# Will this change to a Trainium2 kernel pass its check?

The kernel runs 3 model parts in a row (internlm, longf, tinymoe) on the 8 cores of one Trainium2 chip. It is written with Tile and Bass and kept as a source tree under src/, which a build step joins into one file. The check builds it, runs it in the instruction-level simulator with the race detector on, and compares the outputs with a reference. The source before the change passes.

## The change

~~~diff
--- a/src/internlm/config.py
+++ b/src/internlm/config.py
@@ -9,9 +9,9 @@
 RANGES = ((0, 384), (768, 640))
 BLOCKS = 8
 STEPS = ((0, 3, 0), (3, 6, 1), (6, 8, 1))
-LOAD_X = (0, 1, 9, 12, 13)
-LOAD_GAIN = 2
-LOAD_W = (5, 8)
+LOAD_X = (0, 8, 9, 12, 13)
+LOAD_GAIN = 1
+LOAD_W = (4, 7)
 LOAD_SIN = 11
 LOAD_XO = 17
 LOADS = 18
--- a/src/internlm/plan.py
+++ b/src/internlm/plan.py
@@ -25,7 +25,7 @@
     by_tile = lambda n: ins["internlm_" + n].rearrange("(i p) e -> p i e", p=128)
     gain = (t.gain, ins["internlm_g_a"].rearrange("(p c) -> p c", c=CHUNKS))
     turn = [(t.cs[:, 0], by_tile("cos")), (t.cs[:, 1], by_tile("sin"))]
-    stream.small(nc, k.ring, 0, [*x[0:2], gain, *w, x[2], *turn, *x[3:5]])
+    stream.small(nc, k.ring, 0, [x[0], gain, *w, *x[1:3], *turn, *x[3:5]])
     for j in range(LOAD_XO - 3, LOAD_XO + 1):
         nc.sync.wait_ge(k.ring[j % stream.RING], 16 * (j // stream.RING))
     for arm in nc.sync.switch_core_id(n=IDS):
--- a/src/order/attention.py
+++ b/src/order/attention.py
@@ -14,8 +14,9 @@
     k.here = k.nc.sync.partition_id() == 0
 def pe(k):
     turn.pe(k, 0)
+    project.pe(k, 0, 0, 12)
     turn.pe(k, 1)
-    project.pe(k, 0, 0, 16)
+    project.pe(k, 0, 12, 16)
     project.pe(k, 1, 0, 8)
     turn.pe(k, 2)
     project.pe(k, 1, 8, 16)
--- a/src/order/experts.py
+++ b/src/order/experts.py
@@ -2,7 +2,7 @@
 from src.longf import finish
 from src.tinymoe import down, enter, experts, plan, reduce
 def sp(k):
-    plan.load_pieces(k, 7, 15)
+    plan.load_pieces(k, 6, 15)
 def pe(k):
     enter.spread_pe(k)
     for e in range(5):
--- a/src/order/mlp.py
+++ b/src/order/mlp.py
@@ -6,7 +6,7 @@
 from src.tinymoe import plan as mplan
 def sp(k):
     plan.load_down(k)
-    mplan.load_pieces(k, 3, 7)
+    mplan.load_pieces(k, 3, 6)
     enter.sent_sp(k)
 def pe(k):
     gates.pe(k)
--- a/src/tinymoe/plan.py
+++ b/src/tinymoe/plan.py
@@ -3,7 +3,7 @@
 from src.common.routes import SIXTEEN
 from src.common.types import BF, F32
 from src.internlm.config import TILES
-from src.longf.config import HEADS, MATES
+from src.longf.config import MATES
 from src.tinymoe.config import BIG_PIECES, CHUNKS, LOAD_GATES, PIECES, WIDTH
 PLACES = {
     "h": (R1 + 41600, (128, 3, 12, 32), BF), "y2": (R2 + 28288, (96, 1536), BF), "part": (R2 + 3712, (96, 1536), F32),
@@ -16,7 +16,7 @@
 LOCAL = "gp gq rq xs hp hw hr hs mg mu sl sb hd dw yy pd pa su".split()
 REMOTE = ["x5r", "x6r", "x7r"]
 SENT = ["x5s", "x6s", "x7s"]
-EARLY = 7
+EARLY = 6
 def room(k, j):
     s = k.s
     if j == 0:
@@ -25,14 +25,12 @@
         return [(s.x2s, SIXTEEN * (4 + 2 * 3))]
     if j == 2:
         return [(s.lk, 2), (s.lq, 2)]
-    if j == 3:
-        return [(s.oo, 3), (s.x3s, SIXTEEN * 4 * HEADS)]
-    if j < 6:
-        return [(s.x4s, SIXTEEN * MATES)]
-    if j == 6:
-        return [(s.lo, 1), (s.up, 3), (s.dn, 2), (s.x4bs, SIXTEEN * 2 * MATES)]
+    if j < 5:
+        return [(s.oo, 3), (s.x4s, SIXTEEN * MATES)]
+    if j == 5:
+        return [(s.x4bs, SIXTEEN * 2 * MATES)]
     if j < 9:
-        return []
+        return [(s.lo, 1), (s.up, 3), (s.dn, 2)]
     return [(s.mg, 1), (s.mu, 1), (s.mg, 2), (s.mu, 2), (s.dw, 1), (s.mg, 3)][j - 9 : j - 8]
 def load_small(k):
     stream.small(k.nc, k.ring, LOAD_GATES, [(k.t.gt, k.ins["tinymoe_gates"][:]), (k.t.gm, k.ins["tinymoe_g_m"].rearrange("(p c) -> p c", c=CHUNKS))])
~~~

## Review

The diff rewrites the guards in room() of src/tinymoe/plan.py, drops x3s for piece 3, and moves lo, up and dn waits from piece 6 to pieces 6 to 8. Which bytes do PLACES and the piece tiles take, and how does load_pieces use room() and EARLY?

~~~text
$ cat -n src/tinymoe/plan.py | sed -n '1,75p'
1	from src.common import stream
2	from src.common.arena import R1, R2, R4, SLOTS
3	from src.common.routes import SIXTEEN
4	from src.common.types import BF, F32
5	from src.internlm.config import TILES
6	from src.longf.config import HEADS, MATES
7	from src.tinymoe.config import BIG_PIECES, CHUNKS, LOAD_GATES, PIECES, WIDTH
8	PLACES = {
9	    "h": (R1 + 41600, (128, 3, 12, 32), BF), "y2": (R2 + 28288, (96, 1536), BF), "part": (R2 + 3712, (96, 1536), F32),
10	    "sg": (R2 + 19072, (128, 2, 4, 96), F32), "hid3": (R2 + 12928, (128, 2, 4, 96), BF), "s1": (R2 + 35200, (96, 4, 192), F32),
11	    "got": (R4, (96, 8, 192), F32), "gm": (R4 + 6400, (128, 12), BF), "gt": (R4 + 6432, (96, 5), BF),
12	    "gtf": (R4 + 6464, (96, 5), F32), "gb": (R4 + 6496, (128, 5, 96), F32), "xn": (R4 + 8416, (128, 384), BF), "hown": (R4 + 9184, (64, 12, 32), BF), "hx": (R1 + 14464, (64, 3, 12, 32), BF),
13	    "tb": (R4 + 9952, (96, 192), BF), "diag": (R2 + 3712, (96, 5, 96), BF),
14	    **{f"piece{j}": (SLOTS[j % len(SLOTS)], (128, 4, 1536) if kind == "down" else (128, 12, 512), BF) for j, (kind, _) in enumerate(PIECES)},
15	}
16	LOCAL = "gp gq rq xs hp hw hr hs mg mu sl sb hd dw yy pd pa su".split()
17	REMOTE = ["x5r", "x6r", "x7r"]
18	SENT = ["x5s", "x6s", "x7s"]
19	EARLY = 7
20	def room(k, j):
21	    s = k.s
22	    if j == 0:
23	        return [(s.tx, 2 * TILES), (s.sq, 3 * TILES), (s.acc, TILES)]
24	    if j == 1:
25	        return [(s.x2s, SIXTEEN * (4 + 2 * 3))]
26	    if j == 2:
27	        return [(s.lk, 2), (s.lq, 2)]
28	    if j == 3:
29	        return [(s.oo, 3), (s.x3s, SIXTEEN * 4 * HEADS)]
30	    if j < 6:
31	        return [(s.x4s, SIXTEEN * MATES)]
32	    if j == 6:
33	        return [(s.lo, 1), (s.up, 3), (s.dn, 2), (s.x4bs, SIXTEEN * 2 * MATES)]
34	    if j < 9:
35	        return []
36	    return [(s.mg, 1), (s.mu, 1), (s.mg, 2), (s.mu, 2), (s.dw, 1), (s.mg, 3)][j - 9 : j - 8]
37	def load_small(k):
38	    stream.small(k.nc, k.ring, LOAD_GATES, [(k.t.gt, k.ins["tinymoe_gates"][:]), (k.t.gm, k.ins["tinymoe_g_m"].rearrange("(p c) -> p c", c=CHUNKS))])
39	def load_pieces(k, lo, hi):
40	    for j in range(lo, hi):
41	        kind, e = PIECES[j]
42	        dst, src = getattr(k.t, f"piece{j}"), k.ins["tinymoe_w_" + kind][e]
43	        if kind == "down":
44	            src = src.rearrange("(f p) n -> p f n", p=128)
45	            if j < EARLY:
46	                parts = [(dst[:, :, lo : lo + 512], src[:, :, lo : lo + 512]) for lo in range(0, WIDTH, 512)]
47	            else:
48	                parts = [(dst[:, f], src[:, f]) for f in (slice(0, 2), slice(2, 3), slice(3, 4))]
49	        else:
50	            src = src.rearrange("(p c) n -> p c n", c=CHUNKS)
51	            of = lambda ap, c: ap.rearrange("p (a b) n -> p b a n", b=3)[:, c] if j < EARLY else ap[:, 4 * c : 4 * c + 4]
52	            parts = [(of(dst, c), of(src, c)) for c in range(3)]
53	        stream.large(k.nc, k.big, BIG_PIECES[j], [(parts, room(k, j))])
~~~

PLACES puts each piece j at SLOTS[j % len(SLOTS)], imported from src.common.arena, and EARLY also picks how a piece is split into three parts. Which byte ranges do SLOTS and R1, R2 and R4 have, so that the old tenants of slots 3 to 8 can be found?

~~~text
$ cat -n src/common/arena.py | sed -n '1,40p'
1	from src.common.types import BF, F32
2	CONST = 16512
3	R1 = CONST + 3136
4	R2 = R1 + 43904
5	R4 = R2 + 41504
6	A = R4 + 10336
7	PIECE = 12288
8	B = A + 3 * PIECE
9	C = B + 37888
10	assert C + 3 * PIECE <= 229344
11	SLOTS = [zone + n * PIECE for zone in (A, B, C) for n in range(3)]
12	BANKS = {
13	    0: "x transposed (chunks 0..7); internlm output, blocks 0..2; scores of longf unit 12; longf output and down; expert sum",
14	    1: "x transposed (chunks 8..15); q/k transposed of tiles 3, 4; weights of unit 9; scores of longf unit 13; internlm output, blocks 3..7; longf down; expert sum",
15	    2: "q/k/v, even tiles; scores of unit 9; longf k of tile 1; weights of odd longf units; longf up; y0 turned back; expert sum",
16	    3: "q/k/v, odd tiles; scores of unit 9; longf q/v of tile 1; mix of odd longf units; longf up; y0 of tile 0 turned back; gate, even",
17	    4: "q/k transposed of tiles 0..2, weights of a unit transposed; x1 transposed; norms; up, even",
18	    5: "scores, even units (unit 8 takes 5 and 6); longf k of tile 0; longf up; gate, odd",
19	    6: "scores, odd units; longf q/v of tile 0; longf down; up, odd",
20	    7: "mix of a unit; gates of the expert layer; longf down; rows of the expert layer (5 and 6 too)",
21	}
22	class Places:
23	    def __init__(self, tensors):
24	        self.tensors, self.used = tensors, set()
25	    def __getattr__(self, name):
26	        self.used.add(name)
27	        return self.tensors[name]
28	def place(nc, places):
29	    return Places({n: nc.alloc_sbuf_tensor_at(n, list(shape), dtype, offset=at)[:] for n, (at, shape, dtype) in places.items()})
30	def banks(nc):
31	    every = nc.alloc_psum_tensor("banks", [128, 8, 512], F32)
32	    return [every[:, b] for b in range(8)], [every[:, b].bitcast(BF) for b in range(8)], every[:]
~~~

SLOTS has nine entries: three each from A, B and C of arena.py, with A + 3 * 12288 = B, so pieces 3 to 5 take B and 6 to 8 take C. Which other files place tensors from the zones A, B or C, or name the BIG counts?

~~~text
$ grep -rnE '\b[ABC] \+ |\([ABC], |import .*\b[ABC]\b|arena import|BIG_PIECES|BIG_|\bk\.big\b|load_pieces|load_down|load_up' src
src/tinymoe/down.py:2:from src.tinymoe.config import BIG_PIECES, BLOCKS, EXPERTS, HALF, PIECES, TOKENS
src/tinymoe/down.py:6:    pe.wait_ge(k.big[BIG_PIECES[j] % BIG], 16 * PARTS * (BIG_PIECES[j] // BIG + 1))
src/tinymoe/experts.py:3:from src.tinymoe.config import BIG_PIECES, BLOCKS, CHUNKS, PIECES, SOURCES, TOKENS
src/tinymoe/experts.py:15:    pe.wait_ge(k.big[BIG_PIECES[j] % BIG], 16 * PARTS * (BIG_PIECES[j] // BIG + 1))
src/tinymoe/config.py:13:BIG_PIECES = (5, 6, 8, *range(10, 22))
src/tinymoe/plan.py:2:from src.common.arena import R1, R2, R4, SLOTS
src/tinymoe/plan.py:7:from src.tinymoe.config import BIG_PIECES, CHUNKS, LOAD_GATES, PIECES, WIDTH
src/tinymoe/plan.py:39:def load_pieces(k, lo, hi):
src/tinymoe/plan.py:53:        stream.large(k.nc, k.big, BIG_PIECES[j], [(parts, room(k, j))])
src/main.py:32:    k.ring, k.big = stream.semaphores(tc)
src/internlm/config.py:18:BIG_O = (0, 1, 2, 3)
src/internlm/output.py:3:from src.internlm.config import BIG_O, CHUNKS, FIRST, GROUP, LOAD_XO, OWN, STEPS, TILES, UNITS, block
src/internlm/output.py:12:        for j in BIG_O:
src/internlm/output.py:13:            pe.wait_ge(k.big[j % BIG], 16 * PARTS * (j // BIG + 1))
src/internlm/plan.py:2:from src.common.arena import A, B, R1, R4
src/internlm/plan.py:5:from src.internlm.config import BIG_O, CHUNKS, FIRST, LOAD_XO, TILES, columns_of, tile_of
src/internlm/plan.py:14:    "x": (A, (128, 5, 2048), BF), "wq": (A + 20480, (128, 16, 256), BF), "wk": (A + 28672, (128, 16, 128), BF), "wv": (A + 32768, (128, 16, 128), BF),
src/internlm/plan.py:15:    "wo": (B, (128, 16, 1024), BF), "mixT": (B + 32768, (128, 8, 2, 160), BF),
src/internlm/plan.py:40:        for j in BIG_O:
src/internlm/plan.py:43:                nc.sync.dma_start(k.t.wo[:, 4 * j : 4 * j + 4, b : b + m], src[:, 4 * j : 4 * j + 4, a : a + m]).then_inc(k.big[j % stream.BIG], 16)
src/common/arena.py:8:B = A + 3 * PIECE
src/common/arena.py:9:C = B + 37888
src/common/arena.py:10:assert C + 3 * PIECE <= 229344
src/common/arena.py:11:SLOTS = [zone + n * PIECE for zone in (A, B, C) for n in range(3)]
src/common/consts.py:3:from src.common.arena import CONST
src/order/experts.py:5:    plan.load_pieces(k, 7, 15)
src/order/longf.py:45:    mplan.load_pieces(k, 1, 2)
src/order/longf.py:46:    plan.load_up(k)
src/order/longf.py:47:    mplan.load_pieces(k, 2, 3)
src/order/mlp.py:8:    plan.load_down(k)
src/order/mlp.py:9:    mplan.load_pieces(k, 3, 7)
src/order/attention.py:13:    mplan.load_pieces(k, 0, 1)
src/longf/config.py:16:BIG_O, BIG_UP, BIG_DOWN = 4, 7, 9
src/longf/output.py:5:from src.longf.config import BIG_O, CHUNKS, FIRST_UNIT, HALF, HEADS, LOAD_BO, LOAD_VEC, OWNERS, UNITS
src/longf/output.py:9:    pe.wait_ge(k.big[BIG_O % BIG], 16 * PARTS * (BIG_O // BIG + 1))
src/longf/mlp.py:5:from src.longf.config import BIG_DOWN, BIG_UP, CHUNKS, FIRST_UNIT, HALF, HIDDEN, LOAD_BDOWN, LOAD_BUP, MATES, UNITS
src/longf/mlp.py:28:        pe.wait_ge(k.big[BIG_UP % BIG], 16 * PARTS * (BIG_UP // BIG + 1))
src/longf/mlp.py:55:            pe.wait_ge(k.big[BIG_DOWN % BIG], 16 * PARTS * (BIG_DOWN // BIG + 1))
src/longf/plan.py:2:from src.common.arena import C, R1, R2
src/longf/plan.py:6:from src.longf.config import BIG_DOWN, BIG_O, BIG_UP, HALF, HEADS, LOAD_QKV
(49 lines in all)
~~~

Zone A holds internlm x and wq, wk, wv; zone B holds wo and mixT; src/longf/plan.py imports C, R1 and R2. Which longf tensors lie in C under pieces 6 to 8?

~~~text
$ cat -n src/longf/plan.py | sed -n '1,60p'
1	from src.common import stream
2	from src.common.arena import C, R1, R2
3	from src.common.routes import SIXTEEN
4	from src.common.types import BF, F32
5	from src.internlm.config import LOADS as BEFORE
6	from src.longf.config import BIG_DOWN, BIG_O, BIG_UP, HALF, HEADS, LOAD_QKV
7	PLACES = {
8	    "q": (R2, (128, 2, 256), BF), "kk": (R2 + 1024, (128, 2, 384), BF), "vv": (R2 + 2560, (128, 3, 192), BF),
9	    "lx": (R2 + 3712, (128, 2, 2, 3, 128), BF), "lown": (R2 + 8320, (128, 2, 3, 64), BF), "lmix": (R2 + 9088, (64, 3, 256), BF),
10	    "mixo": (R2 + 10624, (128, 6, 64), BF), "tmp": (R2 + 11392, (128, 384), F32), "x1": (R2 + 12928, (128, 384), F32),
11	    "x1b": (R2 + 14464, (128, 384), BF), "x1T": (R2 + 15232, (128, 3, 2, 64), BF), "xg": (R2 + 16000, (128, 4, 3, 2, 64), BF), "hid": (R2 + 19072, (128, 6, 256), BF),
12	    "part2": (R2 + 22144, (128, 2, 768), BF), "got2": (R2 + 28288, (128, 4, 384), BF), "sum2": (R2 + 31360, (128, 2, 384), F32),
13	    "y1b": (R2 + 34432, (128, 384), BF), "rows": (R2 + 35200, (128, 1536), BF), "vec": (R2 + 38272, (128, 4, 384), BF),
14	    "bqk": (R2 + 41344, (128, 4), BF), "bqf": (R2 + 41376, (128, 4), F32), "bn": (R2 + 41408, (128, 6), F32), "mv": (R2 + 41440, (128, 2), F32),
15	    "ln": (R2 + 41472, (128, 8), F32),
16	    "wq2": (C, (128, 6, 192), BF), "wk2": (C + 2304, (128, 6, 192), BF), "wv2": (C + 4608, (128, 6, 192), BF), "wo2": (C + 6912, (128, 6, 768), BF),
17	    "wu": (C + 16128, (128, 6, 768), BF), "wd": (C + 25344, (128, 6, 768), BF), "y1": (R2 + 22144, (128, 8, 384), BF),
18	}
19	LOCAL = "bl bb lk lq ld la lo st pr rs ct xb xf xt xv up ge dn dc dd zz yb".split()
20	REMOTE = ["x2r0", "x2r1", "x2o", "x2h", "x3r", "x4r", "x4b", "y1c", "y1r"]
21	SENT = ["x2s", "x2hs", "x3s", "x4s", "x4bs", "y1cs", "y1s"]
22	def load_heads(k):
23	    by_chunk = lambda n: k.ins["longf_" + n].rearrange("(h p c) n -> p h c n", h=2, c=3)
24	    loads = [(dst.rearrange("p (h c) n -> p h c n", h=2), by_chunk(n)) for dst, n in ((k.t.wq2, "w_q"), (k.t.wk2, "w_k"), (k.t.wv2, "w_v"))]
25	    stream.small(k.nc, k.ring, BEFORE, loads)
26	def load_biases(k):
27	    t, get = k.t, lambda n: k.ins["longf_" + n]
28	    loads = [
29	        (t.bqk[:, 0:1], get("b_q")[0:128].unsqueeze(1)), (t.bqk[:, 1:2], get("b_k")[0:128].unsqueeze(1)),
30	        (t.bqk[0:64, 2:3], get("b_q")[128:192].unsqueeze(1)), (t.bqk[64:128, 2:3], get("b_k")[128:192].unsqueeze(1)),
31	        (t.rows[64:65, 0:192], get("b_v")[:].unsqueeze(0)),
32	    ]
33	    for dst, src in loads:
34	        k.nc.scalar.dma_start(dst, src).then_inc(k.s.bl, 16)
35	def load_small(k):
36	    t, ins = k.t, k.ins
37	    row = lambda n, lo, hi: ins["longf_" + n][lo:hi].unsqueeze(0)
38	    loads = [(t.rows[0:1, 768:1536], row("b_o", 0, 768))]
39	    for j, n in enumerate(("g_a", "b_a", "g_m", "b_m")):
40	        loads += [(t.vec[64 * h : 64 * h + 64, j], row(n, HALF * h, HALF * h + HALF).to_broadcast([64, HALF])) for h in range(2)]
41	    loads += [(t.rows[0:1, 0:768], row("b_up", 0, 768)), (t.rows[32:33, 0:768], row("b_down", 0, 768))]
42	    stream.small(k.nc, k.ring, LOAD_QKV + 1, loads)
43	def load_big(k, j, dst, name, credits):
44	    src = k.ins["longf_" + name].rearrange("(c p) n -> p c n", p=128)
45	    stream.large(k.nc, k.big, j, [([(dst[:, c : c + 2], src[:, c : c + 2]) for c in (0, 2, 4)], credits)])
46	def load_output(k):
47	    load_big(k, BIG_O, k.t.wo2, "w_o", [])
48	def load_up(k):
49	    load_big(k, BIG_UP, k.t.wu, "w_up", [(k.s.lk, 2), (k.s.lq, 2)])
50	def load_down(k):
51	    load_big(k, BIG_DOWN, k.t.wd, "w_down", [(k.s.x3s, SIXTEEN * 4 * HEADS)])
~~~

In C, wq2, wk2, wv2 and wo2 fill 0 to 16128, wu 16128 to 25344, wd 25344 to 34560, so piece 6 overwrites the first four, piece 7 wo2 and wu, piece 8 wu and wd. Hazards: ring parity of the reordered loads, big counts, lost x3s, C overwritten early, sync blocking. How do small and large reuse semaphores?

~~~text
$ cat -n src/common/stream.py | sed -n '1,40p'
1	RING, BIG, PARTS = 16, 4, 3
2	def semaphores(tc):
3	    return [tc.alloc_semaphore(f"ring{n}") for n in range(RING)], [tc.alloc_semaphore(f"big{n}") for n in range(BIG)]
4	def small(nc, ring, first, loads):
5	    for j, (dst, src) in enumerate(loads, first):
6	        if j >= RING:
7	            nc.sync.wait_ge(ring[j % RING], 16 * (j // RING))
8	        nc.sync.dma_start(dst, src).then_inc(ring[j % RING], 16)
9	def large(nc, big, first, loads):
10	    for j, (parts, credits) in enumerate(loads, first):
11	        assert len(parts) == PARTS
12	        if j >= BIG:
13	            nc.sync.wait_ge(big[j % BIG], 16 * PARTS * (j // BIG))
14	        for sem, value in credits:
15	            nc.sync.wait_ge(sem, value)
16	        for dst, src in parts:
17	            nc.sync.dma_start(dst, src).then_inc(big[j % BIG], 16)
~~~

small waits ring[j % 16] only for j >= 16; large waits the former use of big[j % 4], then the credits, on sync in order. Old indexes 2 and 9 leave 6 loads for w, so w is now 2 to 7. How does project.py use LOAD_W and chunk bounds when 12 chunks precede turn.pe(k, 1)?

~~~text
$ cat -n src/internlm/project.py | sed -n '1,50p'
1	from src.common.stream import RING
2	from src.common.types import ACT, ALU
3	from src.internlm.config import CHUNKS, LOAD_SIN, LOAD_W
4	QKV = (("wq", 0, 256), ("wk", 256, 384), ("wv", 384, 512))
5	def pe(k, i, lo, hi):
6	    pe, t, acc = k.nc.tensor, k.t, k.bank[2 + i % 2]
7	    if lo == 0 and i >= 2:
8	        pe.wait_ge(k.s.rp, i - 1)
9	        pe.wait_ge(k.s.ve, i - 1)
10	    for c in range(lo, hi):
11	        if c % 8 == 0:
12	            pe.wait_ge(k.s.xe, 2 * i + c // 8 + 1)
13	        if c % 8 == 0 and i == 0:
14	            for j in range(LOAD_W[c // 8] - 2, LOAD_W[c // 8] + 1):
15	                pe.wait_ge(k.ring[j % RING], 16 * (j // RING + 1))
16	        for n, (w, a, b) in enumerate(QKV):
17	            last = pe.matmul(acc[:, a:b], t.hT[:, i % 2, c], getattr(t, w)[:, c], start=c == 0 and n == 0, stop=c == CHUNKS - 1, skip_group_check=True)
18	    if hi == CHUNKS:
19	        last.then_inc(k.s.acc, 1)
20	def products_dve(k, i):
21	    dve, t = k.nc.vector, k.t
22	    if i == 0:
23	        for j in (LOAD_SIN - 1, LOAD_SIN):
24	            dve.wait_ge(k.ring[j % RING], 16 * (j // RING + 1))
25	    if i >= 2:
26	        dve.wait_ge(k.s.ra, i - 1)
27	    dve.wait_ge(k.s.sq, 3 * i + 3)
28	    dve.wait_ge(k.s.acc, i + 1)
29	    heads = k.bank[2 + i % 2][:, 0:384].rearrange("t (h e) -> t h e", h=3)
30	    lo, hi = heads[:, :, 0:64], heads[:, :, 64:128]
31	    cos, sin = (t.cs[:, n, i].unsqueeze(1).to_broadcast([128, 3, 64]) for n in range(2))
32	    for n, (part, turn) in enumerate(((lo, cos), (hi, sin), (hi, cos), (lo, sin))):
33	        last = dve.scalar_tensor_tensor(t.rot[:, i % 2, n], part, t.rms[:, i : i + 1], turn, ALU.mult, ALU.mult)
34	    last.then_inc(k.s.rp, 1)
35	def sums(k, i, engine):
36	    t = k.t
37	    if i >= 2:
38	        engine.wait_ge(k.s.kt, i - 1)
39	    engine.wait_ge(k.s.rp, i + 1)
40	    rot, qk = t.rot[:, i % 2], t.qk[:, i % 2]
41	    engine.tensor_tensor(qk[:, :, 0:64], rot[:, 0], rot[:, 1], ALU.subtract)
42	    engine.tensor_tensor(qk[:, :, 64:128], rot[:, 2], rot[:, 3], ALU.add).then_inc(k.s.ra, 1)
43	def value_act(k, i):
44	    a, t = k.nc.scalar, k.t
45	    a.wait_ge(k.s.sq, 3 * i + 3)
46	    a.wait_ge(k.s.rp, i + 1)
47	    a.activation(t.v[:, i], k.bank[2 + i % 2][:, 384:512], ACT.Copy, scale=t.rms[:, i : i + 1]).then_inc(k.s.ve, 1)
~~~

For tile 0, project.pe takes LOAD_W minus 2 to LOAD_W at chunk 0 and again at chunk 8, waits xe at 1 and 2, and adds acc only when hi equals CHUNKS. In every file, who increments and who waits on the counts xe, tx, sq, acc, lo, up, dn, oo, x3s, x4s and x4bs named by the diff, project.py or room()?

~~~text
$ grep -rnE 's\.(xe|tx|sq|acc|lo|dn|oo|x3s|x4s|x4bs)\b|s\.up\b|LOAD_X\b|LOAD_GAIN|EARLY' src
src/tinymoe/reduce.py:8:        k.nc.vector.wait_ge(k.s.x3s, SIXTEEN * 4 * HEADS)
src/tinymoe/reduce.py:12:    k.nc.scalar.wait_ge(k.s.x3s, SIXTEEN * 4 * HEADS)
src/tinymoe/config.py:10:LOAD_GATES, LOAD_GAIN = FIRST + BEFORE, FIRST + BEFORE + 1
src/tinymoe/plan.py:19:EARLY = 7
src/tinymoe/plan.py:23:        return [(s.tx, 2 * TILES), (s.sq, 3 * TILES), (s.acc, TILES)]
src/tinymoe/plan.py:29:        return [(s.oo, 3), (s.x3s, SIXTEEN * 4 * HEADS)]
src/tinymoe/plan.py:31:        return [(s.x4s, SIXTEEN * MATES)]
src/tinymoe/plan.py:33:        return [(s.lo, 1), (s.up, 3), (s.dn, 2), (s.x4bs, SIXTEEN * 2 * MATES)]
src/tinymoe/plan.py:45:            if j < EARLY:
src/tinymoe/plan.py:51:            of = lambda ap, c: ap.rearrange("p (a b) n -> p b a n", b=3)[:, c] if j < EARLY else ap[:, 4 * c : 4 * c + 4]
src/tinymoe/enter.py:6:from src.tinymoe.config import CHUNKS, HALF, LOAD_GAIN, ROWS, SOURCES
src/tinymoe/enter.py:58:    dve.wait_ge(k.ring[LOAD_GAIN % RING], 16 * (LOAD_GAIN // RING + 1))
src/internlm/turn.py:3:from src.internlm.config import CHUNKS, LOAD_GAIN, LOAD_X
src/internlm/turn.py:5:    pe, t, j = k.nc.tensor, k.t, LOAD_X[i]
src/internlm/turn.py:12:            pe.wait_ge(k.s.xe, 2 * (i - 1) + b + 1)
src/internlm/turn.py:15:        last.then_inc(k.s.tx, 1)
src/internlm/turn.py:19:        dve.wait_ge(k.ring[LOAD_GAIN % RING], 16 * (LOAD_GAIN // RING + 1))
src/internlm/turn.py:21:        dve.wait_ge(k.s.acc, i - 1)
src/internlm/turn.py:22:    dve.wait_ge(k.s.tx, 2 * i + b + 1)
src/internlm/turn.py:24:    dve.tensor_tensor(t.hT[:, i % 2, 8 * b : 8 * b + 8], k.bank16[b].rearrange("p (c t) -> p c t", c=8), gain, ALU.mult).then_inc(k.s.xe, 1)
src/internlm/norm.py:4:from src.internlm.config import LOAD_X, WIDTH
src/internlm/norm.py:6:    a, t, sq, j = k.nc.scalar, k.t, k.s.sq, LOAD_X[i]
src/internlm/config.py:12:LOAD_X = (0, 1, 9, 12, 13)
src/internlm/config.py:13:LOAD_GAIN = 2
src/internlm/output.py:14:        pe.wait_ge(s.xe, 2 * TILES)
src/internlm/output.py:31:        last.then_inc(k.s.oo, 1)
src/internlm/output.py:34:    dve.wait_ge(k.s.oo, n + 1)
src/internlm/project.py:12:            pe.wait_ge(k.s.xe, 2 * i + c // 8 + 1)
src/internlm/project.py:19:        last.then_inc(k.s.acc, 1)
src/internlm/project.py:27:    dve.wait_ge(k.s.sq, 3 * i + 3)
src/internlm/project.py:28:    dve.wait_ge(k.s.acc, i + 1)
src/internlm/project.py:45:    a.wait_ge(k.s.sq, 3 * i + 3)
src/internlm/heads.py:10:        pe.wait_ge(k.s.xe, 2 * TILES)
src/longf/parts.py:7:    k.nc.vector.wait_ge(k.s.dn, 1)
src/longf/parts.py:10:    k.nc.scalar.wait_ge(k.s.dn, 2)
src/longf/parts.py:20:                send(g, to_near(arm, peer), t.got2[64 * h : 64 * h + 64, me % MATES], t.part2[rows, tile, HALF * h : HALF * h + HALF], s.x4b, s.x4bs)
src/longf/output.py:23:    last.then_inc(s.lo, 1)
src/longf/output.py:30:    dve.wait_ge(s.lo, 1)
src/longf/mlp.py:23:            send(g, to_near(arm, peer), t.xg[:, me % MATES].rearrange("p c h t -> p (c h t)"), t.x1T.rearrange("p c h t -> p (c h t)"), s.x4r, s.x4s)
src/longf/mlp.py:40:    last.then_inc(s.up, 1)
(47 lines in all)
~~~

turn.pe waits xe 2 * (i - 1) + b + 1; turn.dve adds xe, and from line 21 waits acc i - 1; room's lo, up and dn are raised on longf lines. The listing cut off at 40 of 47 lines. On which engines and in what order do turn, norm and project run around the moved project.pe(k, 0, 0, 12)?

~~~text
$ cat -n src/order/attention.py | sed -n '1,75p'
1	from src.common import consts, warm
2	from src.internlm import attend, gather, heads, norm, output, plan, project, turn
3	from src.longf import handover
4	from src.longf import plan as lplan
5	from src.tinymoe import plan as mplan
6	def sp(k):
7	    plan.load(k)
8	    lplan.load_heads(k)
9	    plan.load_output(k)
10	    lplan.load_output(k)
11	    lplan.load_small(k)
12	    mplan.load_small(k)
13	    mplan.load_pieces(k, 0, 1)
14	    k.here = k.nc.sync.partition_id() == 0
15	def pe(k):
16	    turn.pe(k, 0)
17	    turn.pe(k, 1)
18	    project.pe(k, 0, 0, 16)
19	    project.pe(k, 1, 0, 8)
20	    turn.pe(k, 2)
21	    project.pe(k, 1, 8, 16)
22	    for i in range(2, 5):
23	        u = 2 * (i - 2)
24	        project.pe(k, i, 0, 3)
25	        if u:
26	            attend.mix_pe(k, u - 1)
27	        heads.pe(k, i - 2)
28	        project.pe(k, i, 3, 8)
29	        attend.scores_pe(k, u)
30	        attend.scores_pe(k, u + 1)
31	        if i < 4:
32	            turn.pe(k, i + 1)
33	        project.pe(k, i, 8, 12)
34	        if i == 4:
35	            heads.pe(k, 3)
36	        attend.turn_pe(k, u)
37	        project.pe(k, i, 12, 16)
38	        attend.mix_pe(k, u)
39	        attend.turn_pe(k, u + 1)
40	    attend.scores_pe(k, 6)
41	    attend.scores_pe(k, 7)
42	    attend.mix_pe(k, 5)
43	    heads.pe(k, 4)
44	    attend.turn_pe(k, 6)
45	    attend.scores_pe(k, 8)
46	    attend.scores_pe(k, 9)
47	    attend.mix_pe(k, 6)
48	    attend.turn_pe(k, 7)
49	    warm.pe(k, 2, 0)
50	    attend.mix_pe(k, 7)
51	    warm.pe(k, 3, 0)
52	    attend.turn_pe(k, 8)
53	    attend.turn_pe(k, 9)
54	    warm.pe(k, 3, 0)
55	    attend.mix_pe(k, 8)
56	    warm.pe(k, 3, 0)
57	    attend.mix_pe(k, 9)
58	    output.begin_pe(k, 0)
59	    for b in range(3):
60	        output.block_pe(k, 0, b)
61	def act(k):
62	    lplan.load_biases(k)
63	    k.nc.scalar.preload_act_table_set("natural_log_exp_and_others")
64	    norm.act(k, 0)
65	    norm.act(k, 1)
66	    norm.act(k, 2)
67	    project.value_act(k, 0)
68	    for i in range(2, 5):
69	        u = 2 * (i - 2)
70	        heads.act(k, i - 2)
71	        project.value_act(k, i - 1)
72	        if i < 4:
73	            norm.act(k, i + 1)
74	        attend.exp_act(k, u)
75	        attend.exp_act(k, u + 1)
~~~

PE runs turn 0 and turn 1, then project 0, and act runs norm 0, 1, 2; those lines do not show the DVE order. Does DVE finish both halves of turn 0 before anything that needs turn 1, and what does sent_sp, named in src/order/mlp.py's hunk, put on sync before piece 6?

~~~text
$ grep -rnE 'turn\.dve|sent_sp|products_dve|nc\.sync\b|sync\.(wait|dma|sem|drain)|SENT\b|for x in range|w = \[' src
src/tinymoe/layer.py:47:            nc.sync.dma_start(w[n], ins["tinymoe_w_" + n][e].rearrange(pat, **({"c": NC} if n != "down" else {"p": 128})))
src/tinymoe/plan.py:18:SENT = ["x5s", "x6s", "x7s"]
src/tinymoe/enter.py:36:def sent_sp(k):
src/tinymoe/enter.py:37:    for arm in k.nc.sync.switch_core_id(n=IDS):
src/tinymoe/enter.py:39:            k.nc.sync.wait_ge(k.s.x5s, EIGHT * CORES)
src/tinymoe/enter.py:41:            k.nc.sync.wait_ge(k.s.yb, 1)
src/main.py:23:            k.nc.sync.nop().then_inc(begun, 1)
src/main.py:37:    sems |= {n: tc.alloc_semaphore(n) for n in internlm.LOCAL + longf.LOCAL + tinymoe.LOCAL + internlm.SENT + longf.SENT + tinymoe.SENT}
src/main.py:46:            last = nc.sync.dma_start(out, src, cond=k.here)
src/internlm/layer.py:12:        nc.sync.dma_start(w[:, :, lo : lo + n], ins["internlm_" + src].rearrange("(p c) n -> p c n", c=NC))
src/internlm/layer.py:20:        nc.sync.dma_start(xt[:], x[128 * i : 128 * i + 128, :])
src/internlm/layer.py:88:    nc.sync.dma_start(wo[:], ins["internlm_w_o"].rearrange("(c p) n -> p c n", p=128))
src/internlm/layer.py:94:    nc.sync.dma_start(xo[:], ins["internlm_x"][:, k.bass.ds(k.pid * 256, 256)].rearrange("(i p) n -> p i n", p=128))
src/internlm/project.py:20:def products_dve(k, i):
src/internlm/plan.py:19:SENT = ["x1s", "y0s"]
src/internlm/plan.py:24:    w = [(dst[:, 8 * h : 8 * h + 8], by_chunk(n)[:, 8 * h : 8 * h + 8]) for h in range(2) for dst, n in ((t.wq, "w_q"), (t.wk, "w_k"), (t.wv, "w_v"))]
src/internlm/plan.py:30:        nc.sync.wait_ge(k.ring[j % stream.RING], 16 * (j // stream.RING))
src/internlm/plan.py:31:    for arm in nc.sync.switch_core_id(n=IDS):
src/internlm/plan.py:36:            nc.sync.dma_start(dst, src).then_inc(k.ring[j % stream.RING], 16)
src/internlm/plan.py:39:    for arm in nc.sync.switch_core_id(n=IDS):
src/internlm/plan.py:43:                nc.sync.dma_start(k.t.wo[:, 4 * j : 4 * j + 4, b : b + m], src[:, 4 * j : 4 * j + 4, a : a + m]).then_inc(k.big[j % stream.BIG], 16)
src/internlm/deliver.py:32:    sp, s = k.nc.sync, k.s
src/common/stream.py:7:            nc.sync.wait_ge(ring[j % RING], 16 * (j // RING))
src/common/stream.py:8:        nc.sync.dma_start(dst, src).then_inc(ring[j % RING], 16)
src/common/stream.py:13:            nc.sync.wait_ge(big[j % BIG], 16 * PARTS * (j // BIG))
src/common/stream.py:15:            nc.sync.wait_ge(sem, value)
src/common/stream.py:17:            nc.sync.dma_start(dst, src).then_inc(big[j % BIG], 16)
src/order/mlp.py:10:    enter.sent_sp(k)
src/order/attention.py:14:    k.here = k.nc.sync.partition_id() == 0
src/order/attention.py:93:            turn.dve(k, i, b)
src/order/attention.py:94:    project.products_dve(k, 0)
src/order/attention.py:95:    turn.dve(k, 2, 0)
src/order/attention.py:96:    turn.dve(k, 2, 1)
src/order/attention.py:99:        project.products_dve(k, i - 1)
src/order/attention.py:105:            turn.dve(k, i + 1, 0)
src/order/attention.py:108:            turn.dve(k, i + 1, 1)
src/order/attention.py:111:    project.products_dve(k, 4)
src/longf/layer.py:25:        nc.sync.dma_start(w[n][:], ins["longf_w_" + n].rearrange("(c p) n -> p c n", p=128))
src/longf/layer.py:28:        nc.sync.dma_start(bq[:, 0, j : j + 1], ins["longf_b_" + n][0:128].unsqueeze(1))
src/longf/layer.py:29:        nc.sync.dma_start(bq[0:64, 1, j : j + 1], ins["longf_b_" + n][128:192].unsqueeze(1))
(46 lines in all)
~~~

plan.py line 24 makes w half by half, three loads each: 2 to 4, then 5 to 7; enter.py lines 36 to 41 hold x5s and yb waits. DVE's loop head above attention.py line 93 was not shown. Which banks and waits does turn.py use while project 0 stands open in bank 2?

~~~text
$ cat -n src/internlm/turn.py | sed -n '1,30p'
1	from src.common.stream import RING
2	from src.common.types import ALU
3	from src.internlm.config import CHUNKS, LOAD_GAIN, LOAD_X
4	def pe(k, i):
5	    pe, t, j = k.nc.tensor, k.t, LOAD_X[i]
6	    if i == 0:
7	        pe.wait_ge(k.s.idl, 16)
8	    pe.wait_ge(k.ring[j % RING], 16 * (j // RING + 1))
9	    chunks = t.x[:, i].rearrange("t (p c) -> t c p", c=CHUNKS)
10	    for b in range(2):
11	        if i >= 1:
12	            pe.wait_ge(k.s.xe, 2 * (i - 1) + b + 1)
13	        for c in range(8):
14	            last = pe.transpose(k.bank16[b][:, 128 * c : 128 * c + 128], chunks[:, 8 * b + c], t.ident)
15	        last.then_inc(k.s.tx, 1)
16	def dve(k, i, b):
17	    dve, t = k.nc.vector, k.t
18	    if i == 0 and b == 0:
19	        dve.wait_ge(k.ring[LOAD_GAIN % RING], 16 * (LOAD_GAIN // RING + 1))
20	    if i >= 2:
21	        dve.wait_ge(k.s.acc, i - 1)
22	    dve.wait_ge(k.s.tx, 2 * i + b + 1)
23	    gain = t.gain[:, 8 * b : 8 * b + 8].unsqueeze(2).to_broadcast([128, 8, 128])
24	    dve.tensor_tensor(t.hT[:, i % 2, 8 * b : 8 * b + 8], k.bank16[b].rearrange("p (c t) -> p c t", c=8), gain, ALU.mult).then_inc(k.s.xe, 1)
~~~

plan.py line 24 settles the w order, and line 93 of src/order/attention.py lies in a loop whose head has not been printed. Does that loop serve both halves of turn 0 before turn 1, so that project 0 at chunk 8 gets xe 2 without a PE step that now comes later?

~~~text
$ cat -n src/order/attention.py | sed -n '76,125p'
76	        if i == 4:
77	            heads.act(k, 3)
78	        attend.turned_act(k, u)
79	        attend.turned_act(k, u + 1)
80	    attend.exp_act(k, 6)
81	    heads.act(k, 4)
82	    project.value_act(k, 4)
83	    attend.exp_act(k, 7)
84	    attend.turned_act(k, 6)
85	    attend.turned_act(k, 7)
86	    attend.exp_act(k, 8)
87	    attend.exp_act(k, 9)
88	    attend.turned_act(k, 8)
89	    attend.turned_act(k, 9)
90	def dve(k):
91	    for i in range(2):
92	        for b in range(2):
93	            turn.dve(k, i, b)
94	    project.products_dve(k, 0)
95	    turn.dve(k, 2, 0)
96	    turn.dve(k, 2, 1)
97	    for i in range(2, 5):
98	        u = 2 * (i - 2)
99	        project.products_dve(k, i - 1)
100	        if u:
101	            attend.mixed_dve(k, u - 1)
102	        attend.max_dve(k, u)
103	        attend.max_dve(k, u + 1)
104	        if i < 4:
105	            turn.dve(k, i + 1, 0)
106	        attend.weigh_dve(k, u)
107	        if i < 4:
108	            turn.dve(k, i + 1, 1)
109	        attend.weigh_dve(k, u + 1)
110	        attend.mixed_dve(k, u)
111	    project.products_dve(k, 4)
112	    attend.max_dve(k, 6)
113	    attend.max_dve(k, 7)
114	    attend.mixed_dve(k, 5)
115	    attend.weigh_dve(k, 6)
116	    attend.weigh_dve(k, 7)
117	    attend.mixed_dve(k, 6)
118	    attend.max_dve(k, 8)
119	    attend.max_dve(k, 9)
120	    attend.mixed_dve(k, 7)
121	    attend.weigh_dve(k, 8)
122	    attend.weigh_dve(k, 9)
123	    attend.mixed_dve(k, 8)
124	    attend.mixed_dve(k, 9)
125	    output.dve(k, 0)
~~~

The loop head is i then b, so DVE makes both halves of turn 0 first, and turn.py writes banks 0 and 1 while project 0 uses bank 2. What do the arms of sent_sp hold sync for, now that piece 6 comes after them, and can their counts depend on piece 6?

~~~text
$ cat -n src/tinymoe/enter.py | sed -n '8,66p'
8	    k.nc.scalar.wait_ge(k.s.yb, 1)
9	    k.nc.scalar.activation(k.t.xn, k.t.y1b, ACT.Square, accum_out=k.t.ln[:, 4:5]).then_inc(k.s.rq, 1)
10	def pair_pe(k):
11	    k.nc.tensor.wait_ge(k.s.rq, 1)
12	    k.nc.tensor.wait_ge(k.s.yb, 1)
13	    k.nc.tensor.matmul(k.bank[4][:, 388:389], k.t.pair, k.t.ln[:, 4:5], start=True, stop=True).then_inc(k.s.rq, 1)
14	def rms_act(k):
15	    a, t, rq = k.nc.scalar, k.t, k.s.rq
16	    a.wait_ge(rq, 2)
17	    a.activation(t.ln[:, 5:6], k.bank[4][:, 388:389], ACT.Ln, scale=1.0 / HALF, bias=t.eps6).then_inc(rq, 1)
18	    a.wait_ge(rq, 3)
19	    a.activation(t.ln[:, 6:7], t.ln[:, 5:6], ACT.Exp, scale=-0.5).then_inc(rq, 1)
20	def scale_dve(k):
21	    k.nc.vector.wait_ge(k.s.rq, 4)
22	    k.nc.vector.tensor_scalar(k.t.xn, k.t.y1b, k.t.ln[:, 6:7], None, ALU.mult).then_inc(k.s.xs, 1)
23	def pick_pe(k):
24	    pe, t = k.nc.tensor, k.t
25	    pe.wait_ge(k.s.dd, 1)
26	    pe.wait_ge(k.s.xs, 1)
27	    columns = t.xn.rearrange("r (q c) -> r c q", c=CHUNKS)
28	    for c in range(CHUNKS):
29	        for h in range(2):
30	            out = k.bank[7][32 * h : 32 * h + 32, ROWS * c : ROWS * c + ROWS]
31	            last = pe.matmul(out, columns[:, c], t.pick[:, ROWS * h : ROWS * h + ROWS], start=True, stop=True, skip_group_check=True)
32	    last.then_inc(k.s.hp, 1)
33	def picked_dve(k):
34	    k.nc.vector.wait_ge(k.s.hp, 1)
35	    k.nc.vector.tensor_copy(k.t.hown.rearrange("p c t -> p (c t)"), k.bank[7][0:64, 0 : ROWS * CHUNKS]).then_inc(k.s.hw, 1)
36	def sent_sp(k):
37	    for arm in k.nc.sync.switch_core_id(n=IDS):
38	        if rank(arm) < SOURCES:
39	            k.nc.sync.wait_ge(k.s.x5s, EIGHT * CORES)
40	        else:
41	            k.nc.sync.wait_ge(k.s.yb, 1)
42	def pool(k):
43	    g, t, s = k.nc.gpsimd, k.t, k.s
44	    for arm in g.switch_core_id(n=IDS):
45	        g.wait_ge(s.hw, 1)
46	        for peer in order(rank(arm)) if rank(arm) < SOURCES else ():
47	            send(g, to_any(arm, peer), t.hx[:, rank(arm)], t.hown, s.x5r, s.x5s)
48	def spread_pe(k):
49	    pe, t, s = k.nc.tensor, k.t, k.s
50	    pe.wait_ge(s.con, REP)
51	    pe.wait_ge(s.ge, 3)
52	    pe.wait_ge(s.hw, 1)
53	    pe.wait_ge(s.x5r, EIGHT * SOURCES)
54	    for r in range(SOURCES):
55	        pe.matmul(k.bank[5 + r][:, 0 : ROWS * CHUNKS], t.rep[0:64, :], t.hx[:, r], start=True, stop=True).then_inc(s.hr, 1)
56	def gain_dve(k):
57	    dve, t = k.nc.vector, k.t
58	    dve.wait_ge(k.ring[LOAD_GAIN % RING], 16 * (LOAD_GAIN // RING + 1))
59	    for r in range(SOURCES):
60	        dve.wait_ge(k.s.hr, r + 1)
61	        rows = k.bank[5 + r][:, 0 : ROWS * CHUNKS].rearrange("p (c t) -> p c t", c=CHUNKS)
62	        dve.tensor_tensor(t.h[:, r], rows, t.gm.unsqueeze(2).to_broadcast([128, CHUNKS, ROWS]), ALU.mult).then_inc(k.s.hs, 1)
~~~

enter.py lines 36 to 47 show sent_sp waiting x5s or yb; x5s rises on sends that follow hw, hp and xs, and the printed lines name no piece there. Open: the lines that raise dn, x4s and x4bs were only partly shown.

## Verdict

1. The change reorders the internlm loads, runs 12 chunks of project 0 before turn 1, and moves piece 6 and the piece guards.
2. Ring: plan.py line 24 gives six w loads, so x0 is 0, gain 1, w 2 to 7, x1 8, x2 9. LOAD_W (4, 7) waits 2 to 4 and 5 to 7 in project.py line 14; LOAD_X and LOAD_GAIN match.
3. PE order: attention.py lines 91 to 93 serve both halves of turn 0 first, so xe reaches 2 without turn 1. turn.py writes banks 0 and 1, project 0 bank 2; acc still rises at hi 16, which turn 2 awaits.
4. Zone B, pieces 3 to 5: oo 3 still precedes each on sync. The dropped x3s is awaited earlier by load_down (longf/plan.py line 51). x4s now precedes piece 3, x4bs piece 5.
5. Zone C, pieces 6 to 8 over wq2 to wd: lo 1, up 3, dn 2 still precede piece 6, now at j 6 to 8.
6. Split: EARLY 6 changes the parts of piece 6; readers await all three parts (experts.py line 15, down.py line 6).
7. Weightiest risk: sync blocking in sent_sp before piece 6. x5s and yb show no dependence on a piece. The increments of dn, x4s and x4bs were only partly read, so that chain is open, but a cycle is unlikely.

Forecast: passes.

## The check

~~~text
tile_stack_internlm_longf_tinymoe.py: 42 modules, 1550 lines
Relative error of output 0 in the simulator: 3.439e-03
Relative error of output 1 in the simulator: 5.692e-03
Relative error of output 2 in the simulator: 6.728e-03
1 passed
~~~

## What the pass rests on

The check printed 1 passed, with errors of at most 6.728e-03. Before the change turn.pe(k, 1) waited xe 1 and 2 ahead of project 0, so lines 11 and 12 of project.py were covered there. Does the kernel fail when tile 0 alone loses that xe wait?

Line 12 of src/internlm/project.py guards hT[:, 0]: turn.dve writes each half and adds xe, and project.pe reads it on PE. In the old order turn.pe(k, 1) stood ahead of project 0 and waited xe 1 and 2 itself. Now the first 12 chunks of project 0 precede turn 1, so line 12 orders these reads. Without it for tile 0 the ring waits cover loads of w, not the DVE writes, so the PE reads and DVE writes of hT are unordered, likely a data race.

~~~diff
--- a/src/internlm/project.py
+++ b/src/internlm/project.py
@@ -8,7 +8,7 @@
         pe.wait_ge(k.s.rp, i - 1)
         pe.wait_ge(k.s.ve, i - 1)
     for c in range(lo, hi):
-        if c % 8 == 0:
+        if c % 8 == 0 and i > 0:
             pe.wait_ge(k.s.xe, 2 * i + c // 8 + 1)
         if c % 8 == 0 and i == 0:
             for j in range(LOAD_W[c // 8] - 2, LOAD_W[c // 8] + 1):
~~~

Data race: the build should succeed, then the race detector likely raises RaceCondition in the simulator on hT, between a DVE write in turn.dve at line 24 and a PE matmul read in project.pe at line 17.

~~~text
tile_stack_internlm_longf_tinymoe.py: 42 modules, 1550 lines
E   concourse.bass_interp.WorkerRaceCondition: Worker process crashed during simulation: 1 (exit code 1), 2 (exit code 1), 3 (exit code 1), 4 (exit code 1), 5 (exit code 1), 6 (exit code 1), 7 (exit code 1), 8 (exit code 1)
E   Worker 1 raised bass_rust.RaceCondition: Single-core race (core 0)
E   READ(timed_kernel/hT_117) without proper synchronization with prior op WRITE(timed_kernel/hT_117) which is DVE instruction #1, but this READ is only synchronized with DVE instructions through #0.
E   Prior Instruction I-11433 : DVE TensorTensor wait:S[tx]>=1 out=[dt.bfloat16@timed_kernel/hT_117_set:[[4096, 128], [1, 1024]]] in=[dt.bfloat16@banks_set:[[8192, 128], [1, 1024]], dt.bfloat16@timed_kernel/gain_107_set:[[16, 128], [1, 8], [0, 128]]] op=AluOpType.mult  update:S[xe]++1 layer=timed_kernel
E   Current Instruction I-10718 :  PE Matmult wait:S[ring4]>=16 out=[dt.float32@banks_set+1024:[[4096, 128], [1, 256]]] in=[dt.bfloat16@timed_kernel/wq_130_set:[[4096, 128], [1, 256]], dt.bfloat16@timed_kernel/hT_117_set:[[4096, 128], [1, 128]]] start_tensor_calc=True stop_tensor_calc=False tile_size=(128, 128) tile_position=(0, 0)  layer=timed_kernel
E   Prior WRITE AP: PhysicalAccessPattern(ap=[[4096, 128], [1, 1024]], offset=0, dtype=dt.bfloat16, dynamic_ap_info=None, memref='timed_kernel/hT_117', memsetref='timed_kernel/hT_117_set', shape_register=None, bass_ap=None)
E   Current READ AP: PhysicalAccessPattern(ap=[[4096, 128], [1, 128]], offset=0, dtype=dt.bfloat16, dynamic_ap_info=None, memref='timed_kernel/hT_117', memsetref='timed_kernel/hT_117_set', shape_register=None, bass_ap=None)
E   Shadow view of prior WRITE:55
E   Shadow view of current READ:65
E   Prior Instruction Traceback:
E     File "test_sim_stack_internlm_longf_tinymoe.py", line 1161, in test_tile_stack_internlm_longf_tinymoe
E       _rtest()
E     File "test_sim_stack_internlm_longf_tinymoe.py", line 867, in test_tile_stack_internlm_longf_tinymoe
E       _ret = tile_stack_internlm_longf_tinymoe_kernel(tc, ins, outs)
E     File "src/main.py:41, in tile_stack_internlm_longf_tinymoe_kernel
E       section(k, name, programs, begun and getattr(k.s, begun), {n: getattr(k.s, sem) for n, sem in outputs.items()})
E     File "src/main.py:25, in section
E       program(k)
E     File "src/order/attention.py:94, in order_attention__dve
E       internlm_turn__dve(k, i, b)
E     File "src/internlm/turn.py:24, in internlm_turn__dve
E       dve.tensor_tensor(t.hT[:, i % 2, 8 * b : 8 * b + 8], k.bank16[b].rearrange("p (c t) -> p c t", c=8), gain, common_types__ALU.mult).then_inc(k.s.xe, 1)
E   Current Instruction Traceback:
E     File "test_sim_stack_internlm_longf_tinymoe.py", line 1161, in test_tile_stack_internlm_longf_tinymoe
E       _rtest()
E     File "test_sim_stack_internlm_longf_tinymoe.py", line 867, in test_tile_stack_internlm_longf_tinymoe
E       _ret = tile_stack_internlm_longf_tinymoe_kernel(tc, ins, outs)
E     File "src/main.py:41, in tile_stack_internlm_longf_tinymoe_kernel
E       section(k, name, programs, begun and getattr(k.s, begun), {n: getattr(k.s, sem) for n, sem in outputs.items()})
E     File "src/main.py:25, in section
E       program(k)
E     File "src/order/attention.py:17, in order_attention__pe
E       internlm_project__pe(k, 0, 0, 12)
E     File "src/internlm/project.py:17, in internlm_project__pe
E       last = pe.matmul(acc[:, a:b], t.hT[:, i % 2, c], getattr(t, w)[:, c], start=c == 0 and n == 0, stop=c == internlm_config__CHUNKS - 1, skip_group_check=True)
E   caused by RuntimeError: in instruction I-10718: OpDebugInfo(OpDebugInfoData { op_name: None, tensorizer_id: None, filename: Some("tile_stack_internlm_longf_tinymoe.py"), lineno: Some(411), bass_funcname: Some("internlm_project__pe"), kernel_name: Some("test_tile_stack_internlm_longf_tinymoe:timed_kernel"), 
E   (The other workers' errors are in this exception's `raised`, and on stderr.)
1 failed
~~~

## Why

In src/order/attention.py, PE now runs the first 12 chunks of project 0 before turn 1. Their matmuls read hT, which DVE writes in src/internlm/turn.py, adding to xe. Before the change, turn.pe(k, 1) also waited for xe 1 and 2 ahead of project 0; now the xe wait at line 12 of src/internlm/project.py orders those reads. The changed kernel passed; with that wait removed for tile 0, the run failed with RaceCondition on hT, at the matmul of line 17 against the DVE write of line 24. The runs do not isolate the renumbered loads or the moved piece guards. In both versions that passed, PE waited on xe before project 0 read hT of tile 0, and the version whose early chunks had no such wait ahead of them failed.

Read before the verdict: src/tinymoe/plan.py:1-75, src/common/arena.py:1-40, src/longf/plan.py:1-60, src/common/stream.py:1-40, src/internlm/project.py:1-50, src/order/attention.py:1-75, src/internlm/turn.py:1-30, src/order/attention.py:76-125, src/tinymoe/enter.py:8-66.
